# Will this change to a Trainium2 kernel pass its check?

The kernel runs 3 model parts in a row (pe, gru, lumina) on the 8 cores of one Trainium2 chip. It is written with Tile and Bass and kept as a source tree under src/, which a build step joins into one file. The check builds it, runs it in the instruction-level simulator with the race detector on, and compares the outputs with a reference. The source before the change passes.

## The change

~~~diff
--- a/src/common/arena.py
+++ b/src/common/arena.py
@@ -12,8 +12,6 @@
         self.used = used
     def __getitem__(self, name):
         self.used.add(name)
-        return super().__getitem__(name)
-    def read(self, name):
         return super().__getitem__(name)
 class Arena:
     def __init__(self, nc):
--- a/src/gru/load.py
+++ b/src/gru/load.py
@@ -26,5 +26,5 @@
         k["gb_ol"].append(stream.load(sp, t["gb_ol"][32 * g : 32 * g + 32, :], ins["gru_b_o"][at : at + c.OUT_W].partition_broadcast(32)))
     return k
 def last_rows(nc, t, stream):
-    return [stream.load(nc.sync, t["gxl"][32 * g : 32 * g + 32, :], t.read("y_g")[64:96, c.OUT_W * (g % 2) : c.OUT_W * (g % 2) + c.OUT_W]) for g in range(4)]
+    return [stream.load(nc.sync, t["gxl"][32 * g : 32 * g + 32, :], t["y_g"][64:96, c.OUT_W * (g % 2) : c.OUT_W * (g % 2) + c.OUT_W]) for g in range(4)]
 
--- a/src/gru/out.py
+++ b/src/gru/out.py
@@ -25,7 +25,8 @@
     v = nc.vector
     for ticket in tk["gb_o"] + tk["gb_ol"] + tk["gxl"]:
         stream.need(v, ticket)
-    s.rs.up(v.tensor_tensor(out=t["gyp"][:, :], in0=t.read("y_g")[0:64, 0:768], in1=t["gb_o"][:, :], op=ALU.add))
+    s.y0.wait(v, 1)
+    s.rs.up(v.tensor_tensor(out=t["gyp"][:, :], in0=t["y_g"][0:64, 0:768], in1=t["gb_o"][:, :], op=ALU.add))
     s.rs.up(v.tensor_tensor(out=t["gxl"][:, :], in0=t["gxl"][:, :], in1=t["gb_ol"][:, :], op=ALU.add))
 def add_early(nc, a, t, s):
     s.rs.wait(nc.vector, 1)
--- a/src/gru/section.py
+++ b/src/gru/section.py
@@ -8,19 +8,21 @@
 FREES = (5, 11, 17, 19)
 def section(tc, a, t, k, ins, stream, tk, every):
     nc = tc.nc
-    s = Sems(tc, "g", own="ho fin", pe="pb pt pr pz pn pe pl dn fm ht bt", act="r z n hl da kp", dve="dv h t1 t2 zh om on hm yp yl fy y st fi fo hr rs",
+    s = Sems(tc, "g", own="ho fin", pe="pb pt pr pz pn pe pl dn fm ht bt yr", act="r z n hl da kp y0", dve="y1 dv h t1 t2 zh om on hm yp yl fy y st fi fo hr rs",
              pool="rv rp")
     done = {}
     a.used.clear()
     with tc.tile_critical(name="gru", done=done):
-        tk["gxl"] = load.last_rows(nc, t, stream)
         e = iter(range(mlp.M))
         for b in range(3):
             drive.all_rows(nc, a, t, s, stream, tk, b)
         drive.first_state(nc, a, t, k, s, stream, tk)
         for b in range(3, 6):
             drive.all_rows(nc, a, t, s, stream, tk, b)
-        down_e(nc, a, t, s, e, 5)
+        s.da.wait(nc.tensor, 2)
+        s.dv.wait(nc.tensor, 3)
+        mlp.turn_back(nc, a, t, k, s)
+        down_e(nc, a, t, s, e, 3)
         for gate in (0, 2, 1):
             drive.share(nc, a, t, s, stream, tk, 0, gate)
         for step in range(c.STEPS):
@@ -39,18 +41,10 @@
             recur.turn_state(nc, a, t, k, s, step, "on")
             down_e(nc, a, t, s, e, 2 if step + 1 < c.STEPS else 0)
         out.last(nc, a, t, s)
-        tk |= {"lw_o": [], "lw_gu": []}
-        for part in range(3):
-            s.dn.wait(nc.sync, part + 1)
-            tk["lw_o"] += l_load.w_o(nc, t, ins, stream, part)
-            if part < 2:
-                s.hm.wait(nc.sync, 2 * part + 3)
-                tk["lw_gu"].append(l_load.gate_up(nc, t, ins, stream, part))
-        s.dn.wait(nc.sync, 4)
-        tk |= l_load.rows(nc, t, every, stream)
         recur.store_rest(nc, a, t, s, 0)
         for b in (1, 3, 5):
             drive.store_all(nc, a, t, s, b)
+        mlp.store_rows(nc, a, t, s, 0)
         for step in range(c.STEPS):
             if step:
                 recur.keep(nc, t, s, step)
@@ -62,6 +56,19 @@
         recur.store_main(nc, a, t, s, 0)
         for b in (0, 2, 4):
             drive.store_all(nc, a, t, s, b)
+        mlp.store_rows(nc, a, t, s, 1)
+        s.y0.wait(nc.sync, 1)
+        s.y1.wait(nc.sync, 1)
+        tk["gxl"] = load.last_rows(nc, t, stream)
+        tk |= {"lw_o": [], "lw_gu": []}
+        for part in range(3):
+            s.dn.wait(nc.sync, part + 1)
+            tk["lw_o"] += l_load.w_o(nc, t, ins, stream, part)
+            if part < 2:
+                s.hm.wait(nc.sync, 2 * part + 3)
+                tk["lw_gu"].append(l_load.gate_up(nc, t, ins, stream, part))
+        s.dn.wait(nc.sync, 4)
+        tk |= l_load.rows(nc, t, every, stream)
         for step in range(c.STEPS):
             recur.products(nc, a, t, s, step)
             recur.store_main(nc, a, t, s, step + 1)
--- a/src/pe/front.py
+++ b/src/pe/front.py
@@ -7,19 +7,19 @@
 def names(op, *numbers):
     return " ".join(f"{op}{n}" for n in numbers)
 LAST = attention.PER * len(attention.BLOCKS)
-PE = """H14 T0 H8 T1 H5 c0 H3 T2 B K0 c1 T3 Q0 c2 T4 x0 V0 c3 T5 c4 T6 K1 c5 T7 T8 y0 K2 T9 x1 V1 k0 q0
+PE = """H6 A H8 T0 H8 T1 H5 c0 H3 T2 B K0 c1 T3 Q0 c2 T4 x0 V0 c3 T5 c4 T6 K1 c5 T7 T8 y0 K2 T9 x1 V1 k0 q0
         K3 x2 V2a x3 V2b k1 k2 s0 Q1a V3a s1 s2 w0 Q1b k3 s3 w1 V3b y1 q1 s4 w2 V4 w3 s5 w4 s6 w5 Q2a s7 s8 w6 Q2b
         s9 w7 y2 s10 w8 q2 s11 w9
         """ + " ".join(f"s{n + 2} w{n}" for n in range(10, LAST - 2)) + f" w{LAST - 2} w{LAST - 1}"
 ACT = "T0 T1 c0 W T2 B K0 c1 T3 Q0 c2 T4 V0 c3 T5 c4 T6 K1 c5 T7 T8 K2 T9 V1 K3 V2 e0 e1 e2 Q1 e3 V3 e4 V4 e5 e6 e7 Q2 " + names("e", *range(8, LAST))
-DVE = """S0 G0 N0 S1 G1 S2 N1 G2 A W N2 S3 G3 S4 N3 G4 S5 x0 N4 G5 S6 X0 N5 G6 S7 N6 G7 S8 N7 G8 S9 N8 G9 y0 x1 N9
+DVE = """S0 G0 A N0 S1 G1 S2 N1 G2 W N2 S3 G3 S4 N3 G4 S5 x0 N4 G5 S6 X0 N5 G6 S7 N6 G7 S8 N7 G8 S9 N8 G9 y0 x1 N9
          Y0 X1 x2 k0 x3 X2 q0 X3 Z0 k1 k2 k3 y1 q1 Y1 Z1 d0 y2 Y2 Z2 q2 d1 d2 d3 d4"""
 POOL = "R0 R1 D0 R2 D1 R3 D2 R4 D3 R5 D4 R6 D5 R7 R8 R9"
 TURNS = Turns(pe=PE, act=ACT, dve=DVE)
 UNIT = {"K": 0, "Q": 1, "k": 0, "q": 1, "x": 0, "y": 1, "X": 0, "Y": 1}
 def section(tc, a, t, k, ins, stream):
     nc, tk = tc.nc, {}
-    s = Sems(tc, "pf", own="ws fg fin", pe="bm tr ct pj rt nr pv st2 po fl qt", act="be ht cs qb vv ex ln qs",
+    s = Sems(tc, "pf", own="ws fg fin", pe="gt bm tr ct pj rt nr pv st2 po fl qt", act="be ht cs qb vv ex ln qs",
              dve="vec st ag hr t1 qc ro sq nk kb bd cl fm rc nd", pool="ve rs cd bz")
     def pe(order):
         for op, i, part in steps(order):
@@ -30,6 +30,8 @@
                 ln_a.transpose(nc, a, t, k, s, i)
             elif op == "B":
                 ln_a.biases(nc, a, t, s, stream, tk)
+            elif op == "A":
+                ln_a.turn_vectors(nc, a, t, s, stream, tk)
             elif op == "H":
                 warm(nc, a, t, i, 7)
             elif op in "xy":
@@ -70,7 +72,7 @@
             elif op == "N":
                 ln_a.normalize(nc, t, s, i)
             elif op == "A":
-                ln_a.gain(nc, t, s, stream, tk)
+                ln_a.gain(nc, a, t, s)
             elif op == "W":
                 ln_a.scale_weights(nc, t, s, stream, tk, nc.vector, range(4, 8))
             elif op in "xy":
@@ -95,11 +97,11 @@
     with tc.tile_critical(name="pe_front", done=done):
         tk.update(l_load.cond(nc, t, ins, stream))
         tk.update(load.first(nc, t, ins, stream))
-        load.tables(nc, t, ins, stream, tk, nc.gpsimd, 0)
+        for j in range(2):
+            load.tables(nc, t, ins, stream, tk, nc.gpsimd, j)
         pe("H6 M")
         mod.silu(nc, a, t, s)
         nc.scalar.preload_act_table_set("natural_log_exp_and_others")
-        load.tables(nc, t, ins, stream, tk, nc.scalar, 1)
         tk.update(load.second(nc, t, s, ins, stream, tk))
         tk.update(l_load.modulation(nc, t, ins, stream))
         s.bz.up(nc.gpsimd.memset(t["bvrow"][:, :], 0.0))
--- a/src/pe/ln_a.py
+++ b/src/pe/ln_a.py
@@ -3,14 +3,22 @@
 from src.pe import config as c
 AF = mybir.ActivationFunctionType
 ALU = mybir.AluOpType
-def gain(nc, t, s, stream, tk):
-    stream.need(nc.vector, tk["gb"][0])
-    s.vec.up(nc.vector.tensor_copy(t["gain"][:, :], t["gb_a"][:, 0, :]))
+def turn_vectors(nc, a, t, s, stream, tk):
+    for j, ticket in enumerate(tk["gb"]):
+        stream.need(nc.tensor, ticket)
+        for ch in range(c.K):
+            last = nc.tensor.matmul(a.bank(5, 1, at=8 * j + ch), lhsT=t["gb_row"][:, j, ch :: c.K], rhs=t["ones"][0:1, 0:1], start=True, stop=True, skip_group_check=True)
+    s.gt.up(last)
+def gain(nc, a, t, s):
+    s.gt.wait(nc.vector, 1)
+    nc.vector.tensor_copy(t["gain"][:, :], a.bank(5, 8))
+    s.vec.up(nc.vector.tensor_copy(t["gb_a"][:, :], a.bank(5, 8, at=8)))
 def biases(nc, a, t, s, stream, tk):
     pe = nc.tensor
-    for ticket in [tk["gb"][1]] + tk["w"] + tk["b"]:
+    for ticket in tk["w"] + tk["b"]:
         stream.need(pe, ticket)
-    b_a, one = t["gb_a"][:, 1, :], t["ones"][0:1, 0:1]
+    s.vec.wait(pe, 1)
+    b_a, one = t["gb_a"], t["ones"][0:1, 0:1]
     for m in range(2):
         for ch in range(c.K):
             pe.matmul(a.bank(6, 1, at=m), lhsT=t["wraw"][:, m, ch, :], rhs=b_a[:, ch : ch + 1], start=ch == 0, stop=False)
--- a/src/pe/load.py
+++ b/src/pe/load.py
@@ -11,7 +11,7 @@
         k["x", i] = stream.load(sp, t["x"][:, i, :], x[:, i, :])
         for m, name in weights.get(i, ()):
             k["w"].append(stream.load(sp, t["wraw"][:, m, :, :], ins[name].rearrange("(p j) n -> p j n", j=8)))
-    k["gb"] = [stream.load(act, t["gb_a"][:, j, :], ins[name].rearrange("(p j) -> p j", j=8)) for j, name in enumerate(("pe_g_a", "pe_b_a"))]
+    k["gb"] = [stream.load(act, t["gb_row"][:, j, :], ins[name][:].partition_broadcast(1)) for j, name in enumerate(("pe_g_a", "pe_b_a"))]
     k["b"] = [stream.load(act, t["braw"][:, j, :], ins[name][:].partition_broadcast(1)) for j, name in enumerate(("pe_b_q", "pe_b_k", "pe_b_v"))]
     return k
 def own_rows(nc, t, ins):
--- a/src/pe/mlp.py
+++ b/src/pe/mlp.py
@@ -35,16 +35,20 @@
     s.dn.wait(nc.vector, i + 1)
     s.xm.wait(nc.vector, 2)
     s.yt.up(nc.vector.scalar_tensor_tensor(t["gxT"][:, ch, :], g_part(a, i), t["vec"][:, 48 + ch : 49 + ch], t["xT"][:, ch, :], ALU.mult, ALU.add))
-def turn_back(nc, a, t, k, s, which):
-    s.ge.wait(nc.tensor, M)
-    for i in which:
-        ch = CHUNKS[i]
-        s.yt.wait(nc.tensor, i + 1)
-        last = nc.tensor.transpose(a.bank_bf(4, 128, rows=slice(0, 96), at=128 * ch), t["gxT"][:, ch, :], k.ident)
-    s.yr.up(last)
-def store_rows(nc, a, t, s):
-    s.yr.wait(nc.scalar, s.yr.count())
-    s.y.up(nc.scalar.copy(t["y_g"][:, :], a.bank_bf(4, 1024, rows=slice(0, 96))))
+ROW_BANKS = (5, 7)
+def turn_back(nc, a, t, k, s):
+    for ch in range(8):
+        last = nc.tensor.transpose(a.bank_bf(ROW_BANKS[ch // 4], 128, rows=slice(0, 96), at=128 * (ch % 4)), t["gxT"][:, ch, :], k.ident)
+        if ch % 4 == 3:
+            s.yr.up(last)
+def store_rows(nc, a, t, s, half):
+    eng = nc.vector if half else nc.scalar
+    s.yr.wait(eng, half + 1)
+    out, ps = t["y_g"][:, 512 * half : 512 * half + 512], a.bank_bf(ROW_BANKS[half], 512, rows=slice(0, 96))
+    if half:
+        s.y1.up(eng.tensor_copy(out, ps))
+    else:
+        s.y0.up(eng.copy(out, ps))
 def down_e(nc, a, t, i):
     for n in range(2):
         last = nc.tensor.matmul(a.bank(6, rows=slice(64 * n, 64 * n + 64)), lhsT=t["hid"][:, i, 96:160], rhs=t["w_down"][:, i, 512 * n : 512 * n + 512], start=i == 0, stop=False, skip_group_check=True)
--- a/src/pe/mlp_section.py
+++ b/src/pe/mlp_section.py
@@ -6,7 +6,7 @@
 from src.pe import ln_m, mlp
 def section(tc, a, t, k, ins, stream, tk, every):
     nc = tc.nc
-    s = Sems(tc, "pm", own="ge yt y fin", pe="mt gt lt lp up dn yr", pool="ld", dve="mc lf lw lc se gm xm lq ls lb lf2")
+    s = Sems(tc, "pm", own="ge yt fin", pe="mt gt lt lp up dn", pool="ld", dve="mc lf lw lc se gm xm lq ls lb lf2")
     done = {}
     a.used.clear()
     with tc.tile_critical(name="pe_mlp", done=done):
@@ -31,10 +31,8 @@
         s.lc.wait(nc.tensor, 1)
         for i in range(8):
             mlp.down_g(nc, a, t, s, stream, tk, i)
-        mlp.turn_back(nc, a, t, k, s, range(8))
         for m in range(mlp.M):
             mlp.gelu(nc, a, t, s, m)
-        mlp.store_rows(nc, a, t, s)
         tables.duplicate(nc, t, s, stream, tk)
         s.gm.up(nc.vector.memset(t["gh0"][:, :], 0.0))
         ln_m.residual(nc, a, t, s)
@@ -47,5 +45,5 @@
         for i in range(8):
             fold.projections(nc, t, s, stream, tk, range(3 * i, 3 * i + 3) if i < 2 else range(i + 4, i + 5))
             mlp.finish_g(nc, a, t, s, i)
-        close(nc, a, s, done, "dve act pe pool", [(s.ge, ["hid"]), (s.yt, ["gxT", 0, 1]), (s.y, ["y_g", 2])], [every])
+        close(nc, a, s, done, "dve act pe pool", [(s.ge, ["hid", 2]), (s.yt, ["gxT", 0, 1])], [every])
 
--- a/src/pe/out.py
+++ b/src/pe/out.py
@@ -2,14 +2,11 @@
 from src.pe import config as c
 def buffers(nc):
     return nc.dram_tensor("y0_g", [c.ROWS - c.FIRST, c.D], BF), nc.dram_tensor("y0_e", [c.FIRST, c.D], BF)
-def sends_g(t, buf):
-    place = lambda rank: buf[:, :].rearrange("(t r i) f -> r t i f", t=6, r=8)[rank]
-    return [(place, t["y_g"][:, :])]
-def sends_e(t, buf):
-    place = lambda rank: buf[:, :].rearrange("(r m) (n f) -> r n m f", r=8, n=2)[rank]
-    return [(place, t["y_e"][:, :])]
-def store_g(nc, bufs, out, here):
-    return nc.sync.dma_start(out=out[c.FIRST :, :], in_=bufs[0][:, :], cond=here)
-def store_e(nc, bufs, out, here):
-    return nc.sync.dma_start(out=out[0 : c.FIRST, :], in_=bufs[1][:, :], cond=here)
+def sends(t, bufs):
+    g = lambda rank: bufs[0][:, :].rearrange("(t r i) f -> r t i f", t=6, r=8)[rank]
+    e = lambda rank: bufs[1][:, :].rearrange("(r m) (n f) -> r n m f", r=8, n=2)[rank]
+    return [(g, t["y_g"][:, :]), (e, t["y_e"][:, :])]
+def store(nc, bufs, out, here):
+    return (nc.sync.dma_start(out=out[c.FIRST :, :], in_=bufs[0][:, :], cond=here),
+            nc.sync.dma_start(out=out[0 : c.FIRST, :], in_=bufs[1][:, :], cond=here))
 
--- a/src/pe/plan.py
+++ b/src/pe/plan.py
@@ -16,7 +16,8 @@
     "vec": ("D", 3136, (128, 64), F32),
     "lbd": ("D", 3776, (128, 8), F32),
     "gain": ("D", 3328, (128, 8), F32),
-    "gb_a": ("D", 3424, (128, 2, 8), BF),
+    "gb_a": ("D", 3424, (128, 8), BF),
+    "gb_row": ("D", 39936, (1, 2, 1024), BF),
     "mv": ("D", 3456, (128, 16, 2), F32),
     "rs": ("D", 3584, (128, 16), F32),
     "beff": ("D", 3648, (128, 4), F32),
--- a/src/schedule.py
+++ b/src/schedule.py
@@ -44,23 +44,22 @@
     mlp_section.section(tc, a, t, k, ins, stream, tk, every)
     tc.no_sync_barrier()
     y0, y1 = pe_out.buffers(nc), gru_out.buffer(nc)
-    to_first(tc, pe_out.sends_g(t, y0[0]), [y0[0][:, :]], "y0")
-    tc.no_sync_barrier()
     def before_norm():
         tc.no_sync_barrier()
         gru_section.section(tc, a, t, k, ins, stream, tk, every)
     arrived = exchange.gather(tc, t["hn_all"][:, :, :, :], t["hn_own"][:, :, :], "R p q i -> S p R q i", hold=True, body=before_norm)
-    order.behind(tc, pe_out.store_g(nc, y0, outs[0], pid == 0), arrived, "as below")
     tc.no_sync_barrier()
-    to_first(tc, pe_out.sends_e(t, y0[1]) + gru_out.sends(t, y1), [y0[1][:, :], y1[:, :]], "y1")
+    to_first(tc, pe_out.sends(t, y0), [x[:, :] for x in y0], "y0")
     flag = l_true_max.load_flag(nc, t)
     def before_heads():
         sections.attend(tc, a, t, k, ins, stream, tk)
         l_true_max.again(tc, a, t, k, flag)
     exchange.scatter(tc, [(t["lrecv"][:, :, :, :], t["lsend"][:, :, :, :])], "R p S n i -> S p R n i", before_heads)
+    to_first(tc, gru_out.sends(t, y1), [y1[:, :]], "y1")
+    tc.no_sync_barrier()
     sections.project(tc, a, t, k, ins, stream, tk)
     arrived = exchange.gather(tc, t["lh2_all"][:, :, :, :], t["lh2_own"][:, :, :], "R p q i -> S p R q i")
-    for store in (pe_out.store_e(nc, y0, outs[0], pid == 0), nc.sync.dma_start(out=outs[1][:, :], in_=y1[:, :], cond=pid == 0)):
+    for store in (*pe_out.store(nc, y0, outs[0], pid == 0), nc.sync.dma_start(out=outs[1][:, :], in_=y1[:, :], cond=pid == 0)):
         order.behind(tc, store, arrived, "output stores run beside the layers' work, not beside the exchanges")
     sums = lambda u, body: exchange.scatter(tc, [(t[f"lpr{u}"][:, :], t[f"lps{u}"][:, :])], "R (S i) f -> S (R i) f", body)
     here = pid == 0, pid_act == 0
~~~

## Review

The diff adds the tile gb_row to src/pe/plan.py at D 39936 with 2048 bf16 values on one partition, and moves the turn-back that reads gxT and the copy that writes y_g into the gru section. Which tiles does src/pe/plan.py place over the bytes from 39936 onward, and where does y_g lie?

~~~text
$ cat -n src/pe/plan.py | sed -n '1,80p'
1	from src.common.arena import BF, F32, I32
2	PLAN = {
3	    "x": ("A", 0, (128, 10, 1024), BF),
4	    "hT": ("A", 20480, (128, 8, 1280), BF),
5	    "wraw": ("A", 40960, (128, 3, 8, 128), BF),
6	    "wqkv": ("A", 47104, (128, 3, 8, 128), BF),
7	    "hrow0": ("A", 53248, (128, 1024), BF),
8	    "hrow1": ("A", 55296, (128, 1024), BF),
9	    "hrow2": ("D", 30720, (128, 1024), BF),
10	    "qk0": ("A", 57344, (128, 2, 1280), BF),
11	    "csrow": ("A", 62464, (128, 2, 10, 32), BF),
12	    "w_down": ("A", 0, (128, 32, 1024), BF),
13	    "w_up0": ("B", 0, (128, 8, 2048), BF),
14	    "w_up1": ("B", 32768, (128, 8, 2048), BF),
15	    "w_o": ("C", 0, (128, 8, 1024), BF),
16	    "vec": ("D", 3136, (128, 64), F32),
17	    "lbd": ("D", 3776, (128, 8), F32),
18	    "gain": ("D", 3328, (128, 8), F32),
19	    "gb_a": ("D", 3424, (128, 2, 8), BF),
20	    "mv": ("D", 3456, (128, 16, 2), F32),
21	    "rs": ("D", 3584, (128, 16), F32),
22	    "beff": ("D", 3648, (128, 4), F32),
23	    "raw": ("D", 3680, (128, 2, 12), F32),
24	    "ksm": ("D", 3360, (128, 16), F32),
25	    "fm": ("D", 3808, (128, 8), F32),
26	    "flag": ("D", 3840, (1, 1), I32),
27	    "fmx": ("D", 2912, (128, 2, 3), F32),
28	    "cosT": ("D", 4096, (128, 1280), BF),
29	    "sinT": ("D", 6656, (128, 1280), BF),
30	    "Q": ("D", 9216, (128, 1280), BF),
31	    "K": ("D", 11776, (128, 1280), BF),
32	    "csdup": ("D", 19456, (128, 2, 10, 128), BF),
33	    "V": ("D", 14336, (128, 10, 192), BF),
34	    "bvrow": ("D", 18176, (128, 128), BF),
35	    "braw": ("D", 28672, (1, 3, 128), BF),
36	    "sq0": ("D", 25600, (128, 512), BF),
37	    "sq1": ("D", 26624, (128, 512), BF),
38	    "rope_tmp": ("D", 32768, (128, 2, 512), BF),
39	    "PT": ("D", 19456, (128, 3, 1024), BF),
40	    "nmx": ("D", 27648, (128, 10, 2), BF),
41	    "nmT": ("D", 28160, (128, 256), BF),
42	    "rc": ("D", 30720, (128, 2, 256), F32),
43	    "cl": ("D", 61440, (128, 2, 256), F32),
44	    "send": ("D", 34816, (128, 8, 160), BF),
45	    "recv": ("D", 37376, (128, 8, 160), BF),
46	    "xo_g": ("D", 39936, (96, 1024), BF),
47	    "xo_e": ("D", 41984, (128, 512), BF),
48	    "ls_a": ("D", 43008, (128, 1024), BF),
49	    "b_down": ("D", 46848, (1, 1024), BF),
50	    "b_o": ("D", 49152, (1, 1024), BF),
51	    "ls_m": ("D", 53248, (1, 1024), BF),
52	    "xb_g": ("D", 55296, (96, 1024), F32),
53	    "xb_e": ("D", 59392, (128, 512), F32),
54	    "h2T": ("D", 61440, (128, 8, 160), BF),
55	    "ones": ("D", 64000, (128, 128), BF),
56	    "vrow": ("D", 64256, (64, 128), BF),
57	    "hid": ("D", 4096, (128, 32, 160), BF),
58	    "lb_o": ("D", 19456, (1, 1024), BF),
59	    "xT": ("D", 19456, (128, 8, 96), F32),
60	    "tmp_e": ("D", 16640, (128, 512), F32),
61	    "h2_g": ("D", 25600, (96, 1024), BF),
62	    "h2_e": ("D", 27648, (128, 512), BF),
63	    "y_g": ("D", 28672, (96, 1024), BF),
64	    "y_e": ("D", 30720, (128, 512), BF),
65	}
~~~

src/pe/plan.py gives gb_row bytes 39936 to 44032 of D, since 2 times 1024 times 2 is 4096; xo_g (39936), xo_e (41984) and ls_a (43008) lie on them, and y_g is at 28672. The gxT and gxl tiles were not shown. When, and on which queue, does src/pe/load.py write xo_g, xo_e and ls_a?

~~~text
$ cat -n src/pe/load.py | sed -n '1,75p'
1	from concourse import bass
2	from src.common import rope
3	from src.pe import config as c
4	VECS = (("pe_g_m", 0, 8), ("pe_b_m", 8, 8), ("pe_b_up", 16, 32), ("pe_ls_m", 48, 8), ("pe_b_down", 56, 8))
5	def first(nc, t, ins, stream):
6	    k = {"w": [], "cs": []}
7	    sp, act = nc.sync, nc.scalar
8	    x = ins["pe_x"].rearrange("(n p) d -> p n d", p=128)
9	    weights = {2: ((1, "pe_w_k"), (0, "pe_w_q")), 3: ((2, "pe_w_v"),)}
10	    for i in range(c.TILES):
11	        k["x", i] = stream.load(sp, t["x"][:, i, :], x[:, i, :])
12	        for m, name in weights.get(i, ()):
13	            k["w"].append(stream.load(sp, t["wraw"][:, m, :, :], ins[name].rearrange("(p j) n -> p j n", j=8)))
14	    k["gb"] = [stream.load(act, t["gb_a"][:, j, :], ins[name].rearrange("(p j) -> p j", j=8)) for j, name in enumerate(("pe_g_a", "pe_b_a"))]
15	    k["b"] = [stream.load(act, t["braw"][:, j, :], ins[name][:].partition_broadcast(1)) for j, name in enumerate(("pe_b_q", "pe_b_k", "pe_b_v"))]
16	    return k
17	def own_rows(nc, t, ins):
18	    pid = nc.gpsimd.partition_id()
19	    g = ins["pe_x"][c.FIRST :, :].rearrange("(t s) d -> t s d", t=c.STEPS)
20	    for s in range(c.STEPS):
21	        nc.gpsimd.dma_start(out=t["xo_g"][16 * s : 16 * s + 16, :], in_=g[s, bass.ds(pid * 16, 16), :])
22	    for n in range(2):
23	        nc.gpsimd.dma_start(out=t["xo_e"][64 * n : 64 * n + 64, :], in_=ins["pe_x"][bass.ds(pid * 64, 64), 512 * n : 512 * n + 512])
24	def tables(nc, t, ins, stream, tk, queue, j):
25	    tk["cs"] += rope.load(stream, queue, ins[("pe_cos", "pe_sin")[j]], t["csrow"], j, ((0, 4), (512, 4), (1024, 2)))
26	def second(nc, t, s, ins, stream, tk):
27	    k = {}
28	    for ticket in tk["w"] + tk["cs"] + tk["gb"] + tk["b"]:
29	        stream.need(nc.sync, ticket)
30	    k["vec"] = [stream.load(nc.sync, t["vrow"][row : row + n, :], ins[name].rearrange("(c p) -> c p", p=128)) for name, row, n in VECS]
31	    k["ls_a"] = stream.load(nc.sync, t["ls_a"][:, :], ins["pe_ls_a"][:].partition_broadcast(128))
32	    w_o, w_up = (ins[n].rearrange("(c p) n -> p c n", p=128) for n in ("pe_w_o", "pe_w_up"))
33	    k["w_o"] = [stream.load(nc.sync, t["w_o"][:, 4 * m : 4 * m + 4, :], w_o[:, 4 * m : 4 * m + 4, :]) for m in range(2)]
34	    for half in range(2):
35	        k["w_up", half] = [stream.load(nc.sync, t[f"w_up{half}"][:, 2 * m : 2 * m + 2, :], w_up[:, 2 * m : 2 * m + 2, 2048 * half : 2048 * half + 2048]) for m in range(4)]
36	    k["row"] = {x: stream.load(nc.sync, t[x][:, :], ins[f"pe_{x}"][:].partition_broadcast(1)) for x in ("b_o", "ls_m", "b_down")}
37	    s.hr.wait(nc.sync, c.TILES)
38	    return k
39	def down(nc, t, ins, stream, parts):
40	    w = ins["pe_w_down"].rearrange("(c p) n -> p c n", p=128)
41	    return [stream.load(nc.sync, t["w_down"][:, 4 * m : 4 * m + 4, :], w[:, 4 * m : 4 * m + 4, :]) for m in parts]
~~~

Lines 17-23 put xo_g and xo_e on the gpsimd queue with no wait inside, and line 31 puts ls_a on sync after waits for w, cs, gb and b tickets; no wait on gt is seen there. Where are own_rows and second called, relative to step A and the waits of the sync engine?

~~~text
$ cat -n src/pe/front.py | sed -n '19,98p'
19	UNIT = {"K": 0, "Q": 1, "k": 0, "q": 1, "x": 0, "y": 1, "X": 0, "Y": 1}
20	def section(tc, a, t, k, ins, stream):
21	    nc, tk = tc.nc, {}
22	    s = Sems(tc, "pf", own="ws fg fin", pe="bm tr ct pj rt nr pv st2 po fl qt", act="be ht cs qb vv ex ln qs",
23	             dve="vec st ag hr t1 qc ro sq nk kb bd cl fm rc nd", pool="ve rs cd bz")
24	    def pe(order):
25	        for op, i, part in steps(order):
26	            m = 2 * i + UNIT.get(op, 0)
27	            if op == "M":
28	                mod.turn_cond(nc, a, t, k, s, stream, tk)
29	            elif op == "T":
30	                ln_a.transpose(nc, a, t, k, s, i)
31	            elif op == "B":
32	                ln_a.biases(nc, a, t, s, stream, tk)
33	            elif op == "H":
34	                warm(nc, a, t, i, 7)
35	            elif op in "xy":
36	                qkv.norms(nc, a, t, k, s, TURNS, m)
37	            elif op == "c":
38	                qkv.table_block(nc, a, t, k, s, i)
39	            elif op == "V":
40	                qkv.values(nc, a, t, s, i, part)
41	            elif op in "KQ":
42	                qkv.project(nc, a, t, s, TURNS, m, part)
43	            elif op in "sw":
44	                (attention.scores if op == "s" else attention.weigh)(nc, a, t, s, TURNS, i)
45	            else:
46	                qkv.rotate(nc, a, t, k, s, TURNS, m)
47	    def act(order):
48	        for op, i, _ in steps(order):
49	            if op == "W":
50	                ln_a.scale_weights(nc, t, s, stream, tk, nc.scalar, range(4))
51	            elif op == "T":
52	                ln_a.evacuate(nc, a, t, s, i)
53	            elif op == "B":
54	                ln_a.store_biases(nc, a, t, s)
55	            elif op == "c":
56	                qkv.store_block(nc, a, t, s, i)
57	            elif op == "V":
58	                qkv.store_values(nc, a, t, s, i)
59	            elif op == "e":
60	                attention.exponentials(nc, a, t, s, i)
61	            else:
62	                qkv.add_bias(nc, a, t, s, TURNS, 2 * i + UNIT[op])
63	    def dve(order):
64	        for op, i, _ in steps(order):
65	            m = 2 * i + UNIT.get(op, 0)
66	            if op == "S":
67	                ln_a.stats(nc, t, s, stream, tk, i)
68	            elif op == "G":
69	                ln_a.aggregate(nc, t, s, i)
70	            elif op == "N":
71	                ln_a.normalize(nc, t, s, i)
72	            elif op == "A":
73	                ln_a.gain(nc, t, s, stream, tk)
74	            elif op == "W":
75	                ln_a.scale_weights(nc, t, s, stream, tk, nc.vector, range(4, 8))
76	            elif op in "xy":
77	                qkv.square(nc, t, s, TURNS, m)
78	            elif op in "XY":
79	                qkv.maximum(nc, a, t, s, TURNS, m)
80	            elif op == "Z":
81	                qkv.bound(nc, t, s, TURNS, i)
82	            elif op == "d":
83	                attention.divide(nc, a, t, k, s, i)
84	            else:
85	                qkv.combine(nc, a, t, s, TURNS, m)
86	    def pool(order):
87	        for op, i, _ in steps(order):
88	            if op == "R":
89	                ln_a.rstd(nc, t, k, s, i)
90	            else:
91	                qkv.duplicate(nc, t, s, stream, tk, i)
92	    done = {}
93	    a.used.clear()
94	    attention_true_max.expect_to_skip(tc)
95	    with tc.tile_critical(name="pe_front", done=done):
96	        tk.update(l_load.cond(nc, t, ins, stream))
97	        tk.update(load.first(nc, t, ins, stream))
98	        load.tables(nc, t, ins, stream, tk, nc.gpsimd, 0)
~~~

Lines 14 and 28 to 31 of src/pe/load.py call stream.load for the gb and ls_a transfers and stream.need for the gb tickets, and did not show how either waits. What does src/common/stream.py make a load wait for, and what does need add?

~~~text
$ cat -n src/common/stream.py | sed -n '1,60p'
1	DEPTH = 12
2	class Stream:
3	    def __init__(self, tc):
4	        self.tc = tc
5	        self.rings = {}
6	        self.seen = {}
7	    def load(self, queue, out, in_):
8	        key = str(queue.engine)
9	        if key not in self.rings:
10	            self.rings[key] = [0, [self.tc.alloc_semaphore(f"load_{key.split('.')[-1]}_{i}") for i in range(DEPTH)]]
11	        ring = self.rings[key]
12	        turn, sem = ring[0] // DEPTH, ring[1][ring[0] % DEPTH]
13	        if turn:
14	            queue.wait_ge(sem, 16 * turn)
15	        queue.dma_start(out=out, in_=in_).then_inc(sem, 16)
16	        ring[0] += 1
17	        return sem, 16 * (turn + 1)
18	    def need(self, engine, ticket):
19	        sem, value = ticket
20	        key = (str(engine.engine), sem.num)
21	        if value > self.seen.get(key, 0):
22	            engine.wait_ge(sem, value)
23	            self.seen[key] = value
~~~

src/common/stream.py shows load waiting on its own ring semaphore and need waiting on a landed transfer, so neither waits for a reader of the target. The printed part of src/pe/front.py ended at line 98, with no call of own_rows or load.second so far. What do lines 98 to 150 put on sync and gpsimd ahead of xo_g, xo_e and ls_a?

~~~text
$ cat -n src/pe/front.py | sed -n '94,150p'
94	    attention_true_max.expect_to_skip(tc)
95	    with tc.tile_critical(name="pe_front", done=done):
96	        tk.update(l_load.cond(nc, t, ins, stream))
97	        tk.update(load.first(nc, t, ins, stream))
98	        load.tables(nc, t, ins, stream, tk, nc.gpsimd, 0)
99	        pe("H6 M")
100	        mod.silu(nc, a, t, s)
101	        nc.scalar.preload_act_table_set("natural_log_exp_and_others")
102	        load.tables(nc, t, ins, stream, tk, nc.scalar, 1)
103	        tk.update(load.second(nc, t, s, ins, stream, tk))
104	        tk.update(l_load.modulation(nc, t, ins, stream))
105	        s.bz.up(nc.gpsimd.memset(t["bvrow"][:, :], 0.0))
106	        pool(POOL)
107	        pe(PE)
108	        act(ACT)
109	        dve(DVE)
110	        attention.report(nc, a, t, s)
111	        s.pv.wait(nc.sync, 5)
112	        s.pj.wait(nc.sync, 7)
113	        tk["w_mod"].append(l_load.w_mod(nc, t, ins, stream, 2))
114	        s.ro.wait(nc.sync, 7)
115	        tk["w_down"] = load.down(nc, t, ins, stream, range(6, 8))
116	        close(nc, a, s, done, "dve act pe pool", [(s.fg, ["flag", "send"])])
117	    return tk
~~~

Lines 96 to 103 issue ls_a on sync in load.second before any wait of sync on a PE semaphore in these lines, while step A runs on PE at line 107; own_rows does not occur there. Which banks do the transposes and biases of src/pe/ln_a.py write?

~~~text
$ cat -n src/pe/ln_a.py | sed -n '1,80p'
1	from concourse import mybir
2	from src.common import norm
3	from src.pe import config as c
4	AF = mybir.ActivationFunctionType
5	ALU = mybir.AluOpType
6	def gain(nc, t, s, stream, tk):
7	    stream.need(nc.vector, tk["gb"][0])
8	    s.vec.up(nc.vector.tensor_copy(t["gain"][:, :], t["gb_a"][:, 0, :]))
9	def biases(nc, a, t, s, stream, tk):
10	    pe = nc.tensor
11	    for ticket in [tk["gb"][1]] + tk["w"] + tk["b"]:
12	        stream.need(pe, ticket)
13	    b_a, one = t["gb_a"][:, 1, :], t["ones"][0:1, 0:1]
14	    for m in range(2):
15	        for ch in range(c.K):
16	            pe.matmul(a.bank(6, 1, at=m), lhsT=t["wraw"][:, m, ch, :], rhs=b_a[:, ch : ch + 1], start=ch == 0, stop=False)
17	        pe.matmul(a.bank(6, 1, at=m), lhsT=t["braw"][:, m, :], rhs=one, start=False, stop=True)
18	    row = a.bank(6, 128, rows=slice(0, 1), at=64)
19	    for ch in range(c.K):
20	        pe.matmul(row, lhsT=b_a[:, ch : ch + 1], rhs=t["wraw"][:, 2, ch, :], start=ch == 0, stop=False)
21	    s.bm.up(pe.matmul(row, lhsT=one, rhs=t["braw"][:, 2, :], start=False, stop=True))
22	def store_biases(nc, a, t, s):
23	    s.bm.wait(nc.scalar, 1)
24	    s.bz.wait(nc.scalar, 1)
25	    nc.scalar.copy(t["beff"][:, 0:2], a.bank(6, 2))
26	    s.be.up(nc.scalar.copy(t["bvrow"][0:1, :], a.bank(6, 128, rows=slice(0, 1), at=64)))
27	def scale_weights(nc, t, s, stream, tk, eng, chunks):
28	    s.vec.wait(eng, 1)
29	    for ticket in tk["w"]:
30	        stream.need(eng, ticket)
31	    for ch in chunks:
32	        out, w, g = t["wqkv"][:, :, ch, :], t["wraw"][:, :, ch, :], t["gain"][:, ch : ch + 1]
33	        if eng is nc.scalar:
34	            s.ws.up(eng.activation(out, w, AF.Copy, scale=g))
35	        else:
36	            s.ws.up(eng.tensor_scalar(out, w, g, None, ALU.mult))
37	def stats(nc, t, s, stream, tk, i):
38	    stream.need(nc.vector, tk["x", i])
39	    raw = t["raw"][:, i % 2, :]
40	    for j in range(2):
41	        s.st.up(nc.vector.bn_stats(out=raw[:, 6 * j : 6 * j + 6], in_=t["x"][:, i, 512 * j : 512 * j + 512]))
42	def aggregate(nc, t, s, i):
43	    s.st.wait(nc.vector, 2 * i + 2)
44	    s.ag.up(nc.vector.bn_aggr(out=t["mv"][:, i, :], in_=t["raw"][:, i % 2, :]))
45	def rstd(nc, t, k, s, i):
46	    s.ag.wait(nc.gpsimd, i + 1)
47	    s.rs.up(norm.rstd(nc, t["mv"][:, i, 1:2], t["rs"][:, i : i + 1], k.mhalf[:, 0:1], c.EPS, s.ve))
48	def normalize(nc, t, s, i):
49	    s.rs.wait(nc.vector, i + 1)
50	    s.tr.wait(nc.vector, i - 2)
51	    s.hr.up(norm.normalize(nc, t[f"hrow{i % 3}"][:, :], t["x"][:, i, :], t["mv"][:, i, 0:1], t["rs"][:, i : i + 1]))
52	def transpose(nc, a, t, k, s, i):
53	    s.hr.wait(nc.tensor, i + 1)
54	    s.ht.wait(nc.tensor, i - 1)
55	    ps, h = a.bank_bf(i % 2), t[f"hrow{i % 3}"]
56	    for ch in range(c.K):
57	        last = nc.tensor.transpose(ps[:, 128 * ch : 128 * ch + 128], h[:, ch :: c.K], k.ident)
58	    s.tr.up(last)
59	def evacuate(nc, a, t, s, i):
60	    s.tr.wait(nc.scalar, i + 1)
61	    ps = a.bank_bf(i % 2).rearrange("p (c r) -> p c r", c=c.K)
62	    s.ht.up(nc.scalar.copy(t["hT"][:, :, 128 * i : 128 * i + 128], ps))
~~~

The lines of src/pe/front.py do not call own_rows, whose targets xo_g and xo_e lie on gb_row. Where in src/ are own_rows, turn_cond, warm, silu, vec waits, bank 5, gxT, ones, Sems, close and to_first named?

~~~text
$ grep -rnE 'own_rows|def turn_cond|def warm|def silu|\.bank(_bf)?\(5|vec\.wait|def bank|class Sems|"gxT"|"ones"\]|def close|def to_first' src
src/pe/proj.py:23:            last = pe.matmul(place(a, own, n), lhsT=t["ones"][0:1, 0:96], rhs=t["lb_o"][:, cols], start=False, stop=False, skip_group_check=True)
src/pe/proj.py:26:                pe.matmul(a.bank(2, rows=slice(64 * f, 64 * f + 64)), lhsT=t["ones"][0:1, 0:64], rhs=t["lb_o"][:, 512 * f : 512 * f + 512], start=False, stop=False, skip_group_check=True)
src/pe/mlp.py:37:    s.yt.up(nc.vector.scalar_tensor_tensor(t["gxT"][:, ch, :], g_part(a, i), t["vec"][:, 48 + ch : 49 + ch], t["xT"][:, ch, :], ALU.mult, ALU.add))
src/pe/mlp.py:43:        last = nc.tensor.transpose(a.bank_bf(4, 128, rows=slice(0, 96), at=128 * ch), t["gxT"][:, ch, :], k.ident)
src/pe/mlp.py:57:            last = nc.tensor.matmul(a.bank(bank, rows=slice(64 * n, 64 * n + 64)), lhsT=t["ones"][0:1, 0:64], rhs=t[x][:, 512 * n : 512 * n + 512], start=bank == 1, stop=True, skip_group_check=True)
src/pe/attention_true_max.py:38:                nc.tensor.matmul(a.bank(pair + h, Q, at=Q * kt), lhsT=t["ones"][row, :], rhs=t["nmT"][row, :], start=False, stop=True)
src/pe/ln_m.py:33:    s.vec.wait(nc.tensor, 1)
src/pe/ln_m.py:73:    s.vec.wait(eng, 1)
src/pe/ln_a.py:13:    b_a, one = t["gb_a"][:, 1, :], t["ones"][0:1, 0:1]
src/pe/ln_a.py:28:    s.vec.wait(eng, 1)
src/pe/mlp_section.py:50:        close(nc, a, s, done, "dve act pe pool", [(s.ge, ["hid"]), (s.yt, ["gxT", 0, 1]), (s.y, ["y_g", 2])], [every])
src/pe/load.py:17:def own_rows(nc, t, ins):
src/pe/qkv.py:116:        last = nc.tensor.matmul(ps, lhsT=t["ones"][:, :], rhs=t["bvrow"][:, :], start=False, stop=True)
src/gru/drive.py:21:        last = pe.matmul(out, lhsT=t["gxT"][:, q, :], rhs=t["w_in"][:, q, at : at + BLOCK], start=q == 0, stop=q == c.K - 1)
src/gru/plan.py:8:    "gxT": ("D", 38656, (128, 8, 96), BF),
src/schedule.py:27:    nc.vector.memset(t["ones"][:, :], 1.0)
src/schedule.py:36:        load.own_rows(nc, t, ins)
src/common/first.py:10:def to_first(tc, sends, wholes, stream):
src/common/warm.py:1:def warm(nc, a, t, n, bank=7, times=4):
src/common/warm.py:2:    ones = t["ones"][:, :].unsqueeze(1).broadcast_to([128, times, 128])
src/common/warm.py:4:        nc.tensor.matmul(a.bank(bank, 128 * times).rearrange("p (n c) -> p n c", n=times), lhsT=t["ones"][:, :], rhs=ones, start=True, stop=True)
src/common/arena.py:37:    def bank(self, i, cols=BANK, rows=slice(0, 128), at=0):
src/common/arena.py:42:    def bank_bf(self, i, cols=2 * BANK, rows=slice(0, 128), at=0):
src/common/sems.py:22:class Sems:
src/common/sems.py:37:def close(nc, a, s, done, engines, early=(), dram=(), most=None, late=()):
src/lumina/mlp.py:20:def silu(nc, a, t, s, k, first=0):
src/lumina/bound.py:18:    s.lp.up(nc.tensor.matmul(a.bank(0, 1, at=120), lhsT=t["ones"][0:1, :], rhs=t["lgs"][:, 2:3], start=True, stop=True))
src/lumina/attention_true_max.py:25:        nc.tensor.matmul(ps, lhsT=t["ones"][0:1, :], rhs=t["lnmT"][0:1, :], start=False, stop=True)
src/lumina/mod.py:7:def turn_cond(nc, a, t, k, s, stream, tk):
src/lumina/mod.py:10:def silu(nc, a, t, s):
src/lumina/mod.py:22:        last = nc.tensor.matmul(a.bank(7, c.W, rows=row), lhsT=t["ones"][row, 0:1], rhs=t["bmod"][row, :], start=False, stop=True)
src/lumina/qkv.py:19:    s.pv.up(nc.tensor.matmul(ps, lhsT=t["ones"][0:1, :], rhs=t["lbv"][:, :], start=False, stop=True))
src/lumina/qkv.py:38:    nc.tensor.matmul(a.bank(5 if n == 2 else 6, 256 * n), lhsT=k.head_mean, rhs=cols("lsq"), start=True, stop=True, skip_group_check=True)
src/lumina/qkv.py:46:    s.lr.up(nc.scalar.activation(tmp, a.bank(5 if n == 2 else 6, 256 * n), AF.Ln, bias=k.eps6[:, 0:1]))
~~~

Transposes write banks 0 and 1, biases write bank 6 and warm writes bank 7; own_rows is called at src/schedule.py:36 and ones is set at line 27. Bank 5 use in src/pe/qkv.py is unseen. What in src/schedule.py stands between own_rows and the pe_front section?

~~~text
$ cat -n src/schedule.py | sed -n '14,78p'
14	from src.lumina.plan import PLAN as LUMINA_PLAN
15	from src.pe import attention_true_max, back, front, load, mlp_section
16	from src.pe import out as pe_out
17	from src.pe.plan import PLAN as PE_PLAN
18	def run(tc, ins, outs):
19	    nc = tc.nc
20	    Sems.start()
21	    a = Arena(nc)
22	    k = Consts(tc, a)
23	    t = a.place(PE_PLAN)
24	    a.place(LUMINA_EARLY)
25	    a.place(GRU_PLAN)
26	    a.place(LUMINA_PLAN)
27	    nc.vector.memset(t["ones"][:, :], 1.0)
28	    nc.vector.memset(t["V"][:, :, 64:128], 1.0)
29	    k.early(nc)
30	    k.sums(nc)
31	    tc.no_sync_barrier()
32	    stream = Stream(tc)
33	    def before_mix():
34	        tk = front.section(tc, a, t, k, ins, stream)
35	        tc.no_sync_barrier()
36	        load.own_rows(nc, t, ins)
37	        pid = nc.sync.partition_id()
38	        tc.no_sync_barrier()
39	        attention_true_max.again(tc, a, t, k)
40	        return tk, (pid, nc.scalar.partition_id())
41	    tk, (pid, pid_act) = exchange.scatter(tc, [(t["recv"][:, :, :], t["send"][:, :, :])], body=before_mix)
42	    back.section(tc, a, t, k, ins, stream, tk)
43	    every = mod.gather(tc, t)
44	    mlp_section.section(tc, a, t, k, ins, stream, tk, every)
45	    tc.no_sync_barrier()
46	    y0, y1 = pe_out.buffers(nc), gru_out.buffer(nc)
47	    to_first(tc, pe_out.sends_g(t, y0[0]), [y0[0][:, :]], "y0")
48	    tc.no_sync_barrier()
49	    def before_norm():
50	        tc.no_sync_barrier()
51	        gru_section.section(tc, a, t, k, ins, stream, tk, every)
52	    arrived = exchange.gather(tc, t["hn_all"][:, :, :, :], t["hn_own"][:, :, :], "R p q i -> S p R q i", hold=True, body=before_norm)
53	    order.behind(tc, pe_out.store_g(nc, y0, outs[0], pid == 0), arrived, "as below")
54	    tc.no_sync_barrier()
55	    to_first(tc, pe_out.sends_e(t, y0[1]) + gru_out.sends(t, y1), [y0[1][:, :], y1[:, :]], "y1")
56	    flag = l_true_max.load_flag(nc, t)
57	    def before_heads():
58	        sections.attend(tc, a, t, k, ins, stream, tk)
59	        l_true_max.again(tc, a, t, k, flag)
60	    exchange.scatter(tc, [(t["lrecv"][:, :, :, :], t["lsend"][:, :, :, :])], "R p S n i -> S p R n i", before_heads)
61	    sections.project(tc, a, t, k, ins, stream, tk)
62	    arrived = exchange.gather(tc, t["lh2_all"][:, :, :, :], t["lh2_own"][:, :, :], "R p q i -> S p R q i")
63	    for store in (pe_out.store_e(nc, y0, outs[0], pid == 0), nc.sync.dma_start(out=outs[1][:, :], in_=y1[:, :], cond=pid == 0)):
64	        order.behind(tc, store, arrived, "output stores run beside the layers' work, not beside the exchanges")
65	    sums = lambda u, body: exchange.scatter(tc, [(t[f"lpr{u}"][:, :], t[f"lps{u}"][:, :])], "R (S i) f -> S (R i) f", body)
66	    here = pid == 0, pid_act == 0
67	    sums(0, lambda: sections.first_tile(tc, a, t, k, stream, tk))
68	    sections.second_tile(tc, a, t, k, stream, tk)
69	    l_out.send(tc, t, 0, lambda: sections.finish(tc, a, t, k, 0))
70	    sums(1, lambda: sections.second_down(tc, a, t, k, stream, tk))
71	    l_out.send(tc, t, 1, lambda: sections.finish(tc, a, t, k, 1))
72	    for u in range(2):
73	        l_out.store(nc, t, outs[2], u, here)
~~~

The same grep put Sems and close at src/common/sems.py lines 22 and 37, while their waits were not shown. The changed close of pe_mlp and the new t["y_g"] lookups depend on them. How do up, wait and close order engines?

~~~text
$ cat -n src/common/sems.py | sed -n '1,80p'
1	ENGINES = {"pe": "tensor", "act": "scalar", "dve": "vector", "pool": "gpsimd"}
2	class Sem:
3	    def __init__(self, tc, name):
4	        self.sem = tc.alloc_semaphore(name)
5	        self.n = self.base = 0
6	        self.seen = {}
7	    def rebase(self):
8	        self.base = self.n
9	        return self
10	    def count(self):
11	        return self.n - self.base
12	    def up(self, inst, by=1):
13	        inst.then_inc(self.sem, by)
14	        self.n += by
15	        return self.count()
16	    def wait(self, engine, value):
17	        key = str(engine.engine)
18	        value += self.base
19	        if value > self.base and value > self.seen.get(key, 0):
20	            engine.wait_ge(self.sem, value)
21	            self.seen[key] = value
22	class Sems:
23	    banks = {}
24	    @classmethod
25	    def start(cls):
26	        cls.banks.clear()
27	    def __init__(self, tc, section, own="", **by_engine):
28	        for name in own.split():
29	            setattr(self, name, Sem(tc, f"{section}_{name}"))
30	        for engine, names in by_engine.items():
31	            bank = self.banks.setdefault(engine, [])
32	            for i, name in enumerate(names.split()):
33	                if i == len(bank):
34	                    bank.append(Sem(tc, f"{engine}_{i}"))
35	                assert not hasattr(self, name), name
36	                setattr(self, name, bank[i].rebase())
37	def close(nc, a, s, done, engines, early=(), dram=(), most=None, late=()):
38	    named = [n for _, names in early for n in names]
39	    for sem, names in early:
40	        done[(sem.sem, sem.n)] = a.whole(*names)
41	    if most:
42	        done[(most.sem, most.n)] = a.touched(*named, *late)
43	    for e in engines.split():
44	        s.fin.up(getattr(nc, ENGINES[e]).drain(fusable=True))
45	    done[(s.fin.sem, s.fin.n)] = (a.whole(*late) if most else a.touched(*named)) + list(dram)
~~~

src/schedule.py puts own_rows after pe_front with a barrier at line 35, and close at src/common/sems.py hands touched tiles to the section's end; load.second runs inside the section. What in lib/ speaks of tile_critical and of the race detector?

~~~text
$ grep -rnE 'tile_critical|race_detect|detect_race|happens.before|vector.clock|RaceDetector' lib/concourse
(library or docs, not printed)
~~~

That grep showed tile_rust.pyi saying at 823 and 829 of two calls that they have no effect, or order nothing, in the body of a tile_critical, and race_detector.pyi holding the detector's class at line 112, without its rules. Given that gb_row is read on PE and ls_a is written from sync with no gt wait on sync, does the detector judge by clocks or by overlap in time?

~~~text
$ cat -n lib/concourse/race_detector.pyi | sed -n '100,178p'
(library or docs, not printed)
~~~

race_detector.pyi speaks, for PSEUDO_CORE_BARRIER words, of an engine's clock and of credited waits (lines 149 to 161), so it likely judges by what an engine has learnt, not by time. The diff also moves the turn-back into src/gru/section.py, to banks 5 and 7, and puts that section's sync loads later. What stands ahead of those sync waits and of the turn-back in that section?

~~~text
$ cat -n src/gru/section.py | sed -n '1,80p'
1	from src.common.sems import Sems, close
2	from src.common.warm import warm
3	from src.gru import config as c
4	from src.gru import drive, load, out, recur
5	from src.lumina import fold, ln
6	from src.lumina import load as l_load
7	from src.pe import mlp
8	FREES = (5, 11, 17, 19)
9	def section(tc, a, t, k, ins, stream, tk, every):
10	    nc = tc.nc
11	    s = Sems(tc, "g", own="ho fin", pe="pb pt pr pz pn pe pl dn fm ht bt", act="r z n hl da kp", dve="dv h t1 t2 zh om on hm yp yl fy y st fi fo hr rs",
12	             pool="rv rp")
13	    done = {}
14	    a.used.clear()
15	    with tc.tile_critical(name="gru", done=done):
16	        tk["gxl"] = load.last_rows(nc, t, stream)
17	        e = iter(range(mlp.M))
18	        for b in range(3):
19	            drive.all_rows(nc, a, t, s, stream, tk, b)
20	        drive.first_state(nc, a, t, k, s, stream, tk)
21	        for b in range(3, 6):
22	            drive.all_rows(nc, a, t, s, stream, tk, b)
23	        down_e(nc, a, t, s, e, 5)
24	        for gate in (0, 2, 1):
25	            drive.share(nc, a, t, s, stream, tk, 0, gate)
26	        for step in range(c.STEPS):
27	            for gate in (0, 2, 1):
28	                recur.state_share(nc, a, t, s, stream, tk, step, gate)
29	            if step + 1 < c.STEPS:
30	                drive.share(nc, a, t, s, stream, tk, step + 1, 0)
31	                down_e(nc, a, t, s, e, 1)
32	                drive.share(nc, a, t, s, stream, tk, step + 1, 2)
33	                warm(nc, a, t, 1)
34	            else:
35	                out.early(nc, a, t, s, stream, tk)
36	            recur.turn_state(nc, a, t, k, s, step, "zh")
37	            if step + 1 < c.STEPS:
38	                drive.share(nc, a, t, s, stream, tk, step + 1, 1)
39	            recur.turn_state(nc, a, t, k, s, step, "on")
40	            down_e(nc, a, t, s, e, 2 if step + 1 < c.STEPS else 0)
41	        out.last(nc, a, t, s)
42	        tk |= {"lw_o": [], "lw_gu": []}
43	        for part in range(3):
44	            s.dn.wait(nc.sync, part + 1)
45	            tk["lw_o"] += l_load.w_o(nc, t, ins, stream, part)
46	            if part < 2:
47	                s.hm.wait(nc.sync, 2 * part + 3)
48	                tk["lw_gu"].append(l_load.gate_up(nc, t, ins, stream, part))
49	        s.dn.wait(nc.sync, 4)
50	        tk |= l_load.rows(nc, t, every, stream)
51	        recur.store_rest(nc, a, t, s, 0)
52	        for b in (1, 3, 5):
53	            drive.store_all(nc, a, t, s, b)
54	        for step in range(c.STEPS):
55	            if step:
56	                recur.keep(nc, t, s, step)
57	            recur.gates(nc, a, t, s, step)
58	            recur.store_rest(nc, a, t, s, step + 1)
59	        for ticket in tk["gh0"]:
60	            stream.need(nc.vector, ticket)
61	        s.h.up(nc.vector.tensor_copy(t["gh"][:, :], t["gh0"][:, :]))
62	        recur.store_main(nc, a, t, s, 0)
63	        for b in (0, 2, 4):
64	            drive.store_all(nc, a, t, s, b)
65	        for step in range(c.STEPS):
66	            recur.products(nc, a, t, s, step)
67	            recur.store_main(nc, a, t, s, step + 1)
68	            if step == 3:
69	                out.residuals(nc, t, s, stream, tk)
70	        out.add_last(nc, a, t, s)
71	        s.yl.wait(nc.vector, 1)
72	        ln.stats(nc, t, s, t["gyl"][:, :])
73	        out.add_early(nc, a, t, s)
74	        down_e(nc, a, t, s, e, 5)
75	        ln.mix(nc, a, t, k, s, 2)
76	        ln.unmix(nc, a, t, s, 2)
77	        ln.rstd(nc, t, k, s)
78	        ln.normalize_first(nc, t, s)
79	        down_e(nc, a, t, s, e, 5)
80	        ln.transpose(nc, a, t, k, s, t["lh1"], 2, 3)
~~~

src/gru/section.py lines 42 to 50 queue the lw_o, lw_gu and row loads on sync ahead of the loop of gates at line 54; the new ones follow y0 and y1, and gxl is now loaded before its use at line 69. Bodies of drive and recur were not shown. What does the check report for the gb_row overlap with ls_a?

## Verdict

1. The change loads pe_g_a and pe_b_a into gb_row, D 39936 to 44032 (2 * 1024 * 2 bytes), and PE step A turns them into columns. In src/pe/plan.py, ls_a starts at 43008, so bytes 43008 to 44032 of partition 0, the last 512 values of pe_b_a, are shared.
2. Before, gb_a at 3424 did not touch ls_a, so the waits of load.second on landed tickets (src/pe/load.py 28-29) sufficed.
3. Now sync waits for the gb transfers, which orders write before write. PE reads gb_row after the same tickets. The gt increment is awaited in gain, on DVE. Lines 28-31 of src/pe/load.py put no PE or DVE wait before ls_a; hr comes at line 37. Stream.load waits on its own ring and need on transfers (src/common/stream.py 13-23). The section is a tile_critical, with no automatic barrier inside.
4. So the ls_a write and the PE read in turn_vectors are unordered: a data race, whatever the timing. This weighs most.
5. xo_g and xo_e also lie on gb_row, but own_rows follows the section (src/schedule.py 34-36), whose close drains PE; likely ordered.
6. Open: bank 5 in src/pe/qkv.py, banks 5 and 7 in the gru section, the down_e counts and the later sync order; transposes (banks 0, 1), biases (6) and warm (7) miss bank 5.

Forecast: data race.

## The check

~~~text
tile_stack_pe_gru_lumina.py: 50 modules, 2257 lines
E   concourse.bass_interp.WorkerRaceCondition: Worker process crashed during simulation: 1 (exit code 1), 2 (exit code 1), 3 (exit code 1), 4 (exit code 1), 5 (exit code 1), 6 (exit code 1), 7 (exit code 1), 8 (exit code 1)
E   Worker 1 raised bass_rust.RaceCondition: Single-core race (core 0)
E   WRITE(timed_kernel/ls_a_152) without proper synchronization with prior op READ(timed_kernel/gb_row_123) which is PE instruction #22, but this WRITE is only synchronized with PE instructions through #0. The current op is SDMA packets on HWDGE queue of SP (qSPDynamicHW) engines 0,1,2,3,4,5,6,7,8,9,10,11,12,13,14,15 (#18 on engine 0).
E   Prior Instruction I-466 :  PE Matmult wait:S[load_Activation_2]>=16 out=[dt.float32@banks45_set+520:[[1024, 128], [1, 1]]] in=[dt.bfloat16@timed_kernel/ones_159_set:[[128, 1], [1, 1]], dt.bfloat16@timed_kernel/gb_row_123_set+1024:[[2048, 1], [8, 128]]] start_tensor_calc=True stop_tensor_calc=True tile_size=(32, 128) tile_position=(0, 0)  layer=timed_kernel
E   Current Instruction I-353 :  SP DMACopy wait:S[load_SP_6]>=16 out=[dt.bfloat16@timed_kernel/ls_a_152_set:[[1024, 128], [1, 1024]]] in=[dt.bfloat16@pe_ls_a_set:[[0, 128], [1, 1024]]] queue=qSPDynamicHW mode=Copy oob_is_err=True cce_op=AluOpType.bypass single_packet=False ant_dge_precooked=True  update:S[load_SP_6]+=16 layer=timed_kernel
E   Prior READ AP: PhysicalAccessPattern(ap=[[2048, 1], [8, 128]], offset=1024, dtype=dt.bfloat16, dynamic_ap_info=None, memref='timed_kernel/gb_row_123', memsetref='timed_kernel/gb_row_123_set', shape_register=None, bass_ap=None)
E   Current WRITE AP: PhysicalAccessPattern(ap=[[1024, 128], [1, 1024]], offset=0, dtype=dt.bfloat16, dynamic_ap_info=None, memref='timed_kernel/ls_a_152', memsetref='timed_kernel/ls_a_152_set', shape_register=None, bass_ap=None)
E   Shadow view of prior READ:89
E   Shadow view of current WRITE:152
E   Prior Instruction Traceback:
E     File "test_sim_stack_pe_gru_lumina.py", line 1161, in test_tile_stack_pe_gru_lumina
E       _rtest()
E     File "test_sim_stack_pe_gru_lumina.py", line 867, in test_tile_stack_pe_gru_lumina
E       _ret = tile_stack_pe_gru_lumina_kernel(tc, ins, outs)
E     File "src/main.py:8, in tile_stack_pe_gru_lumina_kernel
E       schedule__run(tc, ins, outs)
E     File "src/schedule.py:41, in schedule__run
E       tk, (pid, pid_act) = common_exchange__scatter(tc, [(t["recv"][:, :, :], t["send"][:, :, :])], body=before_mix)
E     File "src/common/exchange.py:6, in common_exchange__scatter
E       made = body()
E     File "src/schedule.py:34, in before_mix
E       tk = pe_front__section(tc, a, t, k, ins, stream)
E     File "src/pe/front.py:109, in pe_front__section
E       pe(pe_front__PE)
E     File "src/pe/front.py:34, in pe
E       pe_ln_a__turn_vectors(nc, a, t, s, stream, tk)
E     File "src/pe/ln_a.py:10, in pe_ln_a__turn_vectors
E       last = nc.tensor.matmul(a.bank(5, 1, at=8 * j + ch), lhsT=t["gb_row"][:, j, ch :: pe_config__K], rhs=t["ones"][0:1, 0:1], start=True, stop=True, skip_group_check=True)
E   Current Instruction Traceback:
E     File "test_sim_stack_pe_gru_lumina.py", line 1161, in test_tile_stack_pe_gru_lumina
E       _rtest()
E     File "test_sim_stack_pe_gru_lumina.py", line 867, in test_tile_stack_pe_gru_lumina
E       _ret = tile_stack_pe_gru_lumina_kernel(tc, ins, outs)
E     File "src/main.py:8, in tile_stack_pe_gru_lumina_kernel
E       schedule__run(tc, ins, outs)
E     File "src/schedule.py:41, in schedule__run
E       tk, (pid, pid_act) = common_exchange__scatter(tc, [(t["recv"][:, :, :], t["send"][:, :, :])], body=before_mix)
E     File "src/common/exchange.py:6, in common_exchange__scatter
E       made = body()
E     File "src/schedule.py:34, in before_mix
...
E     File "src/common/stream.py:15, in load
E       queue.dma_start(out=out, in_=in_).then_inc(sem, 16)
E   caused by RuntimeError: in instruction I-353: OpDebugInfo(OpDebugInfoData { op_name: None, tensorizer_id: None, filename: Some("tile_stack_pe_gru_lumina.py"), lineno: Some(209), bass_funcname: Some("common_stream__Stream.load"), kernel_name: Some("test_tile_stack_pe_gru_lumina:timed_kernel"), 
E   (The other workers' errors are in this exception's `raised`, and on stderr.)
1 failed
~~~

## Finding the cause

The check reports a race between the ls_a write on SP and the gb_row read of PE step A, as the verdict held; the write knows PE only through instruction 0. Beyond that, down_e in the gru section went from 5 to 3. How do the remaining lines of src/gru/section.py spend the chunk iterator?

~~~text
$ cat -n src/gru/section.py | sed -n '14,93p'
14	    a.used.clear()
15	    with tc.tile_critical(name="gru", done=done):
16	        e = iter(range(mlp.M))
17	        for b in range(3):
18	            drive.all_rows(nc, a, t, s, stream, tk, b)
19	        drive.first_state(nc, a, t, k, s, stream, tk)
20	        for b in range(3, 6):
21	            drive.all_rows(nc, a, t, s, stream, tk, b)
22	        s.da.wait(nc.tensor, 2)
23	        s.dv.wait(nc.tensor, 3)
24	        mlp.turn_back(nc, a, t, k, s)
25	        down_e(nc, a, t, s, e, 3)
26	        for gate in (0, 2, 1):
27	            drive.share(nc, a, t, s, stream, tk, 0, gate)
28	        for step in range(c.STEPS):
29	            for gate in (0, 2, 1):
30	                recur.state_share(nc, a, t, s, stream, tk, step, gate)
31	            if step + 1 < c.STEPS:
32	                drive.share(nc, a, t, s, stream, tk, step + 1, 0)
33	                down_e(nc, a, t, s, e, 1)
34	                drive.share(nc, a, t, s, stream, tk, step + 1, 2)
35	                warm(nc, a, t, 1)
36	            else:
37	                out.early(nc, a, t, s, stream, tk)
38	            recur.turn_state(nc, a, t, k, s, step, "zh")
39	            if step + 1 < c.STEPS:
40	                drive.share(nc, a, t, s, stream, tk, step + 1, 1)
41	            recur.turn_state(nc, a, t, k, s, step, "on")
42	            down_e(nc, a, t, s, e, 2 if step + 1 < c.STEPS else 0)
43	        out.last(nc, a, t, s)
44	        recur.store_rest(nc, a, t, s, 0)
45	        for b in (1, 3, 5):
46	            drive.store_all(nc, a, t, s, b)
47	        mlp.store_rows(nc, a, t, s, 0)
48	        for step in range(c.STEPS):
49	            if step:
50	                recur.keep(nc, t, s, step)
51	            recur.gates(nc, a, t, s, step)
52	            recur.store_rest(nc, a, t, s, step + 1)
53	        for ticket in tk["gh0"]:
54	            stream.need(nc.vector, ticket)
55	        s.h.up(nc.vector.tensor_copy(t["gh"][:, :], t["gh0"][:, :]))
56	        recur.store_main(nc, a, t, s, 0)
57	        for b in (0, 2, 4):
58	            drive.store_all(nc, a, t, s, b)
59	        mlp.store_rows(nc, a, t, s, 1)
60	        s.y0.wait(nc.sync, 1)
61	        s.y1.wait(nc.sync, 1)
62	        tk["gxl"] = load.last_rows(nc, t, stream)
63	        tk |= {"lw_o": [], "lw_gu": []}
64	        for part in range(3):
65	            s.dn.wait(nc.sync, part + 1)
66	            tk["lw_o"] += l_load.w_o(nc, t, ins, stream, part)
67	            if part < 2:
68	                s.hm.wait(nc.sync, 2 * part + 3)
69	                tk["lw_gu"].append(l_load.gate_up(nc, t, ins, stream, part))
70	        s.dn.wait(nc.sync, 4)
71	        tk |= l_load.rows(nc, t, every, stream)
72	        for step in range(c.STEPS):
73	            recur.products(nc, a, t, s, step)
74	            recur.store_main(nc, a, t, s, step + 1)
75	            if step == 3:
76	                out.residuals(nc, t, s, stream, tk)
77	        out.add_last(nc, a, t, s)
78	        s.yl.wait(nc.vector, 1)
79	        ln.stats(nc, t, s, t["gyl"][:, :])
80	        out.add_early(nc, a, t, s)
81	        down_e(nc, a, t, s, e, 5)
82	        ln.mix(nc, a, t, k, s, 2)
83	        ln.unmix(nc, a, t, s, 2)
84	        ln.rstd(nc, t, k, s)
85	        ln.normalize_first(nc, t, s)
86	        down_e(nc, a, t, s, e, 5)
87	        ln.transpose(nc, a, t, k, s, t["lh1"], 2, 3)
88	        ln.store(nc, a, t, s, t["hn_own"][:, :, :], 2, 3)
89	        down_e(nc, a, t, s, e, mlp.M)
90	        s.z.wait(nc.tensor, c.STEPS)
91	        s.dn.up(mlp.spread_e(nc, a, t, stream, tk))
92	        s.bt.up(fold.biases(nc, a, t, stream, tk))
93	        s.yp.wait(nc.tensor, 2)
~~~

The last down_e takes mlp.M, so the cut from 5 to 3 drops no chunk that these lines show. Lines 22 to 24 turn rows back into banks 5 and 7 after da 2 and dv 3. Which banks and waits does src/gru/drive.py use for its blocks, stores and shares?

~~~text
$ cat -n src/gru/drive.py | sed -n '1,75p'
1	from src.gru import config as c
2	R, Z, N = 0, 1, 2
3	BLOCK, BANKS = 384, (0, 1, 2, 5, 7, 3)
4	def rows(g):
5	    return slice(32 * g, 32 * g + 32)
6	def selectors(nc, t, k, s):
7	    s.se.up(nc.vector.memset(t["gsel"][:, :, :], 0.0))
8	    s.se.wait(nc.vector, 1)
9	    nc.vector.memset(t["gsel"][96:97, :, :], 1.0)
10	    s.se.up(nc.vector.tensor_copy(t["gsel"][0:96, :, 0:16], k.ident[0:96, 0:96].rearrange("p (t i) -> p t i", t=c.STEPS)))
11	def all_rows(nc, a, t, s, stream, tk, b):
12	    pe = nc.tensor
13	    if b == 0:
14	        for ticket in tk["w_in"]:
15	            stream.need(pe, ticket)
16	    if b == 5:
17	        s.hm.wait(pe, 1)
18	    at = BLOCK * b
19	    out = a.bank(BANKS[b], BLOCK, rows=slice(0, 96))
20	    for q in range(c.K):
21	        last = pe.matmul(out, lhsT=t["gxT"][:, q, :], rhs=t["w_in"][:, q, at : at + BLOCK], start=q == 0, stop=q == c.K - 1)
22	    s.pb.up(last)
23	def driven(t, at, w):
24	    return t["gdrz"][:, at : at + w] if at < 1536 else t["gdn"][:, at - 1536 : at - 1536 + w]
25	def store_all(nc, a, t, s, b):
26	    src, out = a.bank(BANKS[b], BLOCK, rows=slice(0, 96)), driven(t, BLOCK * b, BLOCK)[0:96]
27	    if b % 2:
28	        s.pb.wait(nc.scalar, b + 1)
29	        s.da.up(nc.scalar.copy(out, src))
30	    else:
31	        s.pb.wait(nc.vector, b + 1)
32	        s.dv.up(nc.vector.tensor_copy(out, src))
33	def share(nc, a, t, s, stream, tk, step, gate):
34	    pe = nc.tensor
35	    for ticket in tk["gb"]:
36	        stream.need(pe, ticket)
37	    (s.r, s.z, s.t2)[gate].wait(pe, step)
38	    s.dv.wait(pe, gate + 1)
39	    s.da.wait(pe, gate + 1)
40	    for g in range(c.FOLD):
41	        pe.matmul(a.bank(gate, c.W, rows(g)), lhsT=t["gsel"][:, step, :], rhs=driven(t, c.D * gate + c.W * g, c.W), start=True, stop=gate == 2, skip_group_check=True)
42	def first_state(nc, a, t, k, s, stream, tk):
43	    for ticket in tk["gh0"]:
44	        stream.need(nc.tensor, ticket)
45	    s.h.wait(nc.tensor, 1)
46	    s.pt.up(turn(nc, a, t["gh0"], k, True, True))
47	def turn(nc, a, part, k, start, stop):
48	    nc.tensor.matmul(a.bank(3, 128), lhsT=part[:, 0:128], rhs=k.ident, start=start, stop=stop, skip_group_check=True)
49	    for half in range(2):
50	        last = nc.tensor.matmul(a.bank(4, 128, rows=slice(64 * half, 64 * half + 64)), lhsT=part[:, 128:192], rhs=k.ident, start=start, stop=stop, skip_group_check=True)
51	    return last
~~~

Blocks 3 and 4 take banks 5 and 7, so da 2 and dv 3 cover the turn-back, and share waits on t2 before warm's bank 7. After the section, own_rows writes xo_g and xo_e over gb_row too. Does touched in src/common/arena.py hand gb_row, and the bytes under it, to the end of pe_front?

~~~text
$ cat -n src/common/arena.py | sed -n '1,60p'
1	from concourse import mybir
2	BF = mybir.dt.bfloat16
3	F32 = mybir.dt.float32
4	I32 = mybir.dt.int32
5	SIZE = {BF: 2, F32: 4, I32: 4}
6	REGIONS = {"A": (0, 65536), "B": (65536, 65536), "C": (131072, 16384), "D": (147456, 65344)}
7	TOTAL = 212800
8	BANK = 512
9	class Tensors(dict):
10	    def __init__(self, used):
11	        super().__init__()
12	        self.used = used
13	    def __getitem__(self, name):
14	        self.used.add(name)
15	        return super().__getitem__(name)
16	class Arena:
17	    def __init__(self, nc):
18	        self.nc = nc
19	        base = -(-nc.sbuf_base // 32) * 32
20	        self.slab = nc.alloc_sbuf_tensor("arena_slab", [128, TOTAL], mybir.dt.uint8)
21	        self.base = base
22	        self.pairs = [nc.alloc_psum_tensor(f"banks{2 * i}{2 * i + 1}", [128, 2 * BANK], F32) for i in range(4)]
23	        self.used = set()
24	        self.t = Tensors(self.used)
25	    def place(self, plan):
26	        for name, (region, offset, shape, dtype) in plan.items():
27	            start, room = REGIONS[region]
28	            size = SIZE[dtype]
29	            for n in shape[1:]:
30	                size *= n
31	            assert offset % 32 == 0 and offset + size <= room, (name, offset, size, room)
32	            assert name not in self.t, name
33	            self.t[name] = self.nc.alloc_sbuf_tensor_at(name, list(shape), dtype, offset=self.base + start + offset)
34	        return self.t
35	    def bank(self, i, cols=BANK, rows=slice(0, 128), at=0):
36	        start = BANK * (i % 2) + at
37	        assert start + cols <= 2 * BANK
38	        self.used.add(i // 2)
39	        return self.pairs[i // 2][rows, start : start + cols]
40	    def bank_bf(self, i, cols=2 * BANK, rows=slice(0, 128), at=0):
41	        return self.bank(i, cols // 2, rows, at // 2).bitcast(BF)
42	    def whole(self, *names):
43	        out = []
44	        for n in names:
45	            x = self.pairs[n] if isinstance(n, int) else dict.__getitem__(self.t, n)
46	            out.append(x[tuple(slice(None) for _ in x.shape)])
47	        return out
48	    def touched(self, *but):
49	        names = [n for n in self.used if n not in but]
50	        return self.whole(*sorted(names, key=str))
~~~

Lines 48 to 50 of src/common/arena.py hand every used name but the early ones to the section's end, gb_row included, so own_rows is likely ordered behind pe_front. The ls_a load lies inside the section and needs its own order. Does a gt wait on sync before ls_a let the check go through?

The message names the write of ls_a, a sync-queue DMA, against the earlier read of gb_row by PE in turn_vectors (src/pe/ln_a.py), at offset 1024, which is the pe_b_a row. The change places gb_row at D 39936 with 4096 bytes, while ls_a starts at 43008 (src/pe/plan.py), so the row's last 1024 bytes are shared. In load.second (src/pe/load.py) sync waits for the landed w, cs, gb and b transfers and then issues vec and ls_a; the gb tickets order the two writes, but nothing there waits for the PE matmuls that read gb_row. Their increment gt is awaited by DVE in gain. The gb_row line in the plan together with step A set off the race.

~~~diff
--- a/src/pe/load.py
+++ b/src/pe/load.py
@@ -28,6 +28,7 @@
     for ticket in tk["w"] + tk["cs"] + tk["gb"] + tk["b"]:
         stream.need(nc.sync, ticket)
     k["vec"] = [stream.load(nc.sync, t["vrow"][row : row + n, :], ins[name].rearrange("(c p) -> c p", p=128)) for name, row, n in VECS]
+    s.gt.wait(nc.sync, 1)
     k["ls_a"] = stream.load(nc.sync, t["ls_a"][:, :], ins["pe_ls_a"][:].partition_broadcast(128))
     w_o, w_up = (ins[n].rearrange("(c p) n -> p c n", p=128) for n in ("pe_w_o", "pe_w_up"))
     k["w_o"] = [stream.load(nc.sync, t["w_o"][:, 4 * m : 4 * m + 4, :], w_o[:, 4 * m : 4 * m + 4, :]) for m in range(2)]
~~~

The ls_a write is ordered behind the PE reads of gb_row, so this race should disappear. Step A needs only the gb transfers and earlier PE work, so no cycle of waits is likely. The check likely passes, though the later uses of banks 5 and 7 were not all read.

~~~text
tile_stack_pe_gru_lumina.py: 50 modules, 2258 lines
Relative error of output 0 in the simulator: 3.136e-03
Relative error of output 1 in the simulator: 4.564e-03
Relative error of output 2 in the simulator: 5.013e-03
1 passed
~~~

## Why

The change places gb_row at D 39936 with 4096 bytes in src/pe/plan.py, while ls_a starts at 43008, so the two share 1024 bytes of partition 0. In step A, turn_vectors in src/pe/ln_a.py reads gb_row on PE. In load.second in src/pe/load.py, sync waited for the landed gb transfers before loading ls_a, but not for gt, the increment after those reads. The check reported a RaceCondition between that ls_a write and that gb_row read; with s.gt.wait(nc.sync, 1) before the ls_a load as the sole further edit, it passed.

To carry away: in these runs, waiting for gb_row's landing left its PE read unordered with the ls_a load over shared bytes, waiting for the read's increment held, and the source before, where gb_a and ls_a shared no bytes, passed without that wait.

Read before the verdict: src/pe/plan.py:1-80, src/pe/load.py:1-75, src/pe/front.py:19-98, src/common/stream.py:1-60, src/pe/front.py:94-150, src/pe/ln_a.py:1-80, src/schedule.py:14-78, src/common/sems.py:1-80, lib/concourse/race_detector.pyi:100-178, src/gru/section.py:1-80.
